# Will this change to a Trainium2 kernel pass its check?

The kernel runs 3 model parts in a row (gemma, jetmoe, whisper) on the 8 cores of one Trainium2 chip. It is written with Tile and Bass and kept as a source tree under src/, which a build step joins into one file. The check builds it, runs it in the instruction-level simulator with the race detector on, and compares the outputs with a reference. The source before the change passes.

## The change

~~~diff
--- a/src/jetmoe/body.py
+++ b/src/jetmoe/body.py
@@ -5,7 +5,7 @@
 from src.common.sync import section, shift_code
 from src.jetmoe.combine import finish_sums, hand_on, send_rows, start_sums
 from src.jetmoe.config import (
-    AHEAD, BATCHES, COMPLETE, DOWN, E, LAST, N_GROUPS, N_PIECES, SEND_BEHIND, SENDS, TB,
+    AHEAD, BATCHES, COMPLETE, DOWN, E, LAST, N_GROUPS, N_PIECES, SEND_BEHIND, SENDS, SHARED_AT, TB,
 )
 from src.jetmoe.dispatch import (
     evacuate_gathered, evacuate_half, evacuate_tile, gather_tile, norm_scales, slot_scales_prepare, sum_squares,
@@ -13,13 +13,12 @@
 )
 from src.jetmoe.down import copy_rows, cut_windows, down_pieces, turn_windows
 from src.jetmoe.overflow import recompute_dense
-from src.jetmoe.plan import LATE
+from src.jetmoe.plan import DOWN_BANKS, LATE
 from src.jetmoe.route import load_slots_in_use, load_window_starts
-from src.jetmoe.routed import (
-    Projection, activate_gate, gate_projection, multiply_up, up_projection_rest, up_projection_start,
-)
+from src.jetmoe.routed import activate_gate, gate_projection, multiply_up, up_projection
 from src.jetmoe.shared import (
-    shared_activate, shared_gather_send, shared_products, shared_rows_exchange, shared_turn, take_shared_rows,
+    shared_activate, shared_down_bank, shared_down_products, shared_gather_send, shared_products, shared_rows_exchange,
+    shared_turn, take_shared_rows,
 )
 LEAP = {DVE: 22, ACT: 160, POOL: 203}
 def preload(k, function):
@@ -34,8 +33,8 @@
         "squares:0 transpose:0 gather:0 take:0",
         "transpose:1 gather:1 half:1:0:act half:1:1:dve squares:1 preload:silu",
         "products:0",
-        """norms:0:2 products:1 activate:0 activate:1 squares:2 transpose:2 gather:2 take:2 norms:2:3 products:2
-        turn:0 turn:1 activate:2""",
+        """norms:0:2 products:1 activate:0 activate:1 squares:2 transpose:2 gather:2 turn:0 turn:1 take:2 norms:2:3
+        products:2 activate:2""",
     )
     play(k, order[step], STAGES)
     if step == TB - 1:
@@ -48,36 +47,37 @@
     k.hidden += shared_gather_send(k, 1)
 def connect_hidden(k):
     k.hidden_tiles()
-    k.ex_hidden = open_exchange(k, [k.hs_all], 6, 0, "b", patient=False)
+    k.ex_hidden = open_exchange(k, [k.hs_all], 6, 1, "b", patient=False)
 def connect(k, following):
     k.received_tiles(following)
     remote = [k.s_recv, *k.y_recv, k.following]
     k.ex = open_exchange(k, remote, SENDS, 1, "a", patient=False)
 def shared_expert(k):
     play(k, "load_slots", STAGES)
-def gate_section(k, p):
+def gate_up_section(k, p):
     nc = k.nc
-    with section(k.tc, "gate") as done:
+    with section(k.tc, "gate_up") as done:
         k.shape_reg = nc.tensor.shape_register(0)
         nc.tensor.move_shape([k.shape_reg], [[(1, k.n_slots)]])
         shared_activate(k, TB - 1, p)
         gate_projection(k, p)
         activate_gate(k, p)
-        used = [k.hsT[-1], k.hs_last, k.sg_last, k.rstd, k.c.ident, k.sg, k.hT, k.rs_wide, k.pick, k.slot_rstd, *k.bank]
-        done(p.tile3, 4, *used, *k.ring.read())
-def up_start_section(k, p):
-    with section(k.tc, "up_start") as done:
-        p.up = Projection(k, p, 1)
-        up_projection_start(k, p)
-        done(p.started, 1, k.hT, *k.bank, *k.ring.read())
-def up_section(k, p):
-    with section(k.tc, "up") as done:
-        up_projection_rest(k, p)
+        up_projection(k, p)
+        multiply_up(k, p)
+        used = [k.hsT[-1], k.hs_last, k.sg_last, k.rstd, k.c.ident, k.rs_wide, k.pick, k.slot_rstd]
+        done(p.tile3, 4, *used, k.hid, *k.bank, *k.ring.read())
+        done(p.upped, N_BANKS, k.sg, k.hT)
+def down_start_section(k, p):
+    with section(k.tc, "down_start") as done:
+        p.down = Reader(k.ring, k.nc.tensor, p, 2 * N_PIECES, len(DOWN), P, spent=p.spent)
+        down_pieces(k, p, range(SHARED_AT))
+        k.nc.tensor.wait_ge(p.upped, N_BANKS)
+        for b in range(TB):
+            shared_down_products(k, p, b)
         take_shared_rows(k, p)
-        multiply_up(k, p)
-        done(p.sent, TB, k.s_send, k.hs_all, k.wsd)
-        done(p.summed, TB, k.hid, k.c.zeros, *k.bank, *k.ring.read())
-        done(p.upped, N_BANKS, k.sg, k.hT)
+        done(p.sent, TB, k.s_send, k.hs_all, k.wsd, *(shared_down_bank(k, b) for b in range(2)))
+        summing = [k.bank[b] for b, (first, _) in enumerate(DOWN_BANKS) if first < DOWN[0][3]]
+        done(p.summed, TB, k.hid, *summing, *k.ring.read())
 def down_section(k, p):
     with section(k.tc, "down") as done:
         for i, groups in enumerate(BATCHES):
@@ -85,8 +85,7 @@
         done(p.rows[N_GROUPS - 1], 2, k.yw, k.c.ident, k.hid, *k.bank)
         for n, i in enumerate(k.ring.last_pieces()):
             done(p.spent, n + 1, k.ring.slots[i % k.ring.n])
-        p.down = Reader(k.ring, k.nc.tensor, p, 2 * N_PIECES, len(DOWN), P, spent=p.spent)
-        down_pieces(k, p, range(0, COMPLETE[0] + 2))
+        down_pieces(k, p, range(SHARED_AT, COMPLETE[0] + 2))
         turn_windows(k, p, 0)
         turn_windows(k, p, 1)
         down_pieces(k, p, range(COMPLETE[0] + 2, len(DOWN)))
@@ -101,13 +100,12 @@
         k.nc.gpsimd.wait_ge(k.ring.freed, SEND_BEHIND)
 def routed_expert(k):
     p = k.p
-    gate_section(k, p)
+    gate_up_section(k, p)
     k.hidden += shared_gather_send(k, 2)
     load_window_starts(k)
-    up_start_section(k, p)
     for arrival in k.hidden:
         k.ex_hidden.arrive(arrival)
-    up_section(k, p)
+    down_start_section(k, p)
     k.free("hs_all")
 def overflow_check(k):
     flag = k.nc.values_load(k.flag[:], min_val=0, max_val=N_CORES * E + E)
@@ -115,6 +113,7 @@
         recompute_dense(k)
 def down_and_sums(k, between):
     shared_rows_exchange(k)
+    k.ex_hidden.settle()
     written = {DVE: k.hid, ACT: k.s_send, POOL: k.rstd}
     shift_code(k.nc, {which: (n, written[which]) for which, n in LEAP.items()})
     down_section(k, k.p)
--- a/src/jetmoe/config.py
+++ b/src/jetmoe/config.py
@@ -21,7 +21,7 @@
 N_PIECES = ND * F // PIECE
 BLOCKS_PER_PIECE = PIECE // P
 RING = 12
-UP_START = 11
+SHARED_AT = 4
 BANKWISE = 3
 GROUPS = ((0, 6), (6, 4), (10, 3), (13, 3))
 N_GROUPS = len(GROUPS)
--- a/src/jetmoe/layer.py
+++ b/src/jetmoe/layer.py
@@ -57,6 +57,6 @@
         return self.tile(name + "_last" * (i == LAST), f"{name}{i}", [P, 2, batch_width(i)])
 class Pipeline(Signals):
     def __init__(self, k):
-        names = ("started", "tile3", "scales", "gated", "silu", "scaled", "upped", "filled", "summed", "taken", "sent", "spent")
+        names = ("tile3", "scales", "gated", "silu", "scaled", "upped", "filled", "summed", "sent", "spent")
         super().__init__(k.sems, *names, **dict.fromkeys(("full", "cut", "turned", "rows"), N_GROUPS))
 
--- a/src/jetmoe/routed.py
+++ b/src/jetmoe/routed.py
@@ -3,10 +3,10 @@
 from src.common.ring import Reader, Sums, spans
 from src.common.sync import in_turn
 from src.jetmoe.config import (
-    BANKWISE, BLOCKS_PER_PIECE, CAP, ND, NF, N_PIECES, PER_BANK, STRIDE, TB, UP_START,
+    BANKWISE, BLOCKS_PER_PIECE, CAP, ND, NF, N_PIECES, PER_BANK, STRIDE, TB,
 )
 from src.jetmoe.dispatch import slot_scales
-from src.jetmoe.shared import shared_down_products, shared_turn
+from src.jetmoe.shared import shared_turn
 def slots_matmul(k, out, lhsT, rhs, first, **how):
     if not first:
         out, rhs = (ap.shape_from_register(k.shape_reg) for ap in (out, rhs))
@@ -23,8 +23,7 @@
             before.pop((j, f), lambda: None)()
             start, last = j == 0 and sums.opens(f), j == ND - 1
             mm = slots_matmul(k, sums[f], piece[:, ts(at, P)], k.hT[:, j, :], j == 0, start=start, stop=last)
-            sems = [p.started] if (self.phase, j, f) == (1, 0, 0) else []
-            self.reader.took(i, mm, *sems, *[p.filled] * (last and sums.completes(f)))
+            self.reader.took(i, mm, *[p.filled] * (last and sums.completes(f)))
         assert not before
 def hidden_sums(k):
     return Sums(k.bank, spans(NF, PER_BANK), CAP, STRIDE)
@@ -42,22 +41,11 @@
     projection.run(rows(3, 5, range(last)))
     wait(p.scales, 2)
     projection.run(rows(3, 5, (last,)) + rows(5, ND, range(NF)))
-def up_projection_start(k, p):
+def up_projection(k, p):
     wait = k.nc.tensor.wait_ge
     freed = {(0, PER_BANK * b): lambda b=b: wait(p.gated, b + 1) for b in range(N_BANKS)}
     order = [(j, f) for first, n in hidden_sums(k).spans for j in range(BANKWISE) for f in range(first, first + n)]
-    p.up.run(order + [(j, f) for j in range(BANKWISE, UP_START) for f in range(NF)], freed)
-def up_projection_rest(k, p):
-    for b in range(TB):
-        j = UP_START + b
-        p.up.run([(j, f) for f in range(NF - 1)])
-        if b:
-            k.nc.tensor.wait_ge(p.sent, b)
-        p.up.run([(j, NF - 1)])
-        shared_down_products(k, p, b)
-    j = UP_START + TB
-    p.up.run([(j, f) for f in range(NF)], {(j, NF - 1): lambda: k.nc.tensor.wait_ge(p.sent, TB)})
-    p.up.run([(j, f) for j in range(UP_START + TB + 1, ND) for f in range(NF)])
+    Projection(k, p, 1).run(order + [(j, f) for j in range(BANKWISE, ND) for f in range(NF)], freed)
 def activate_gate(k, p):
     sums, nc = hidden_sums(k), k.nc
     def scale(dst, src):
--- a/src/jetmoe/shared.py
+++ b/src/jetmoe/shared.py
@@ -45,30 +45,27 @@
     nj, tokens, mine = P // 16, slice(*HIDDEN[n]), k.hsT[n]
     return [
         k.ex_hidden.everyone(
-            k.hs_all[:, js, tokens], src, "R (j i) f -> S (R i) j f", sizes={"j": js.stop - js.start}, tracked=False,
-            later=True,
+            k.hs_all[:, js, tokens], src, "R (j i) f -> S (R i) j f", sizes={"j": js.stop - js.start}, later=True,
         )
         for src, js in ((mine[:, 0, :], slice(0, nj)), (mine[0:FSB, 1, :], slice(nj, FSJ)))
     ]
-def shared_down_place(k):
-    return k.bank[N_BANKS - 1][:, 512 - DSL : 512]
+def shared_down_bank(k, b):
+    return k.bank[N_BANKS - 2 + b % 2]
+def shared_down_place(k, b):
+    return shared_down_bank(k, b)[:, ts(b // 2, DSL)]
 def shared_down_products(k, p, b):
+    if b >= 2:
+        k.nc.tensor.wait_ge(p.sent, b - 1)
     for j in range(FSJ):
         mm = k.nc.tensor.matmul(
-            shared_down_place(k), k.hs_all[:, j, ts(b, P)], k.wsd[:, j, :],
-            start=False, stop=j == FSJ - 1, skip_group_check=True,
+            shared_down_place(k, b), k.hs_all[:, j, ts(b, P)], k.wsd[:, j, :],
+            start=b < 2 and j == 0, stop=j == FSJ - 1, skip_group_check=True,
         )
         p(mm, *[p.summed] * (j == FSJ - 1))
 def take_shared_rows(k, p):
-    nc = k.nc
     for b in range(TB):
-        nc.scalar.wait_ge(p.summed, b + 1)
-        copy = take(nc, ACT, k.s_send[:, b, :], shared_down_place(k))
-        if b < TB - 1:
-            copy.then_inc(p.taken, 1)
-            nc.scalar.wait_ge(p.taken, b + 1)
-            copy = nc.scalar.activation(shared_down_place(k), k.c.zero_columns(DSL), AF.Copy)
-        copy.then_inc(p.sent, 1)
+        k.nc.scalar.wait_ge(p.summed, b + 1)
+        take(k.nc, ACT, k.s_send[:, b, :], shared_down_place(k, b)).then_inc(p.sent, 1)
 def shared_rows_exchange(k):
     rows = k.s_recv[:].rearrange("m (r f) -> m r f", r=N_CORES)
     k.ex.everyone(rows, k.s_send[:], rearrange="R (S i) b f -> S (i b) R f")
~~~

## Review

The change moves the shared down products from the up section into a new down_start section and drops tracked=False from the sends into hs_all. This read of src/jetmoe/body.py is to show the order of sections and exchanges around those lines.

~~~text
$ cat -n src/jetmoe/body.py | sed -n '1,80p'
1	from src.common.exchange import open_exchange
2	from src.common.hw import ACT, AF, DVE, N_BANKS, N_CORES, P, POOL
3	from src.common.order import play
4	from src.common.ring import Reader
5	from src.common.sync import section, shift_code
6	from src.jetmoe.combine import finish_sums, hand_on, send_rows, start_sums
7	from src.jetmoe.config import (
8	    AHEAD, BATCHES, COMPLETE, DOWN, E, LAST, N_GROUPS, N_PIECES, SEND_BEHIND, SENDS, TB,
9	)
10	from src.jetmoe.dispatch import (
11	    evacuate_gathered, evacuate_half, evacuate_tile, gather_tile, norm_scales, slot_scales_prepare, sum_squares,
12	    transpose_tile,
13	)
14	from src.jetmoe.down import copy_rows, cut_windows, down_pieces, turn_windows
15	from src.jetmoe.overflow import recompute_dense
16	from src.jetmoe.plan import LATE
17	from src.jetmoe.route import load_slots_in_use, load_window_starts
18	from src.jetmoe.routed import (
19	    Projection, activate_gate, gate_projection, multiply_up, up_projection_rest, up_projection_start,
20	)
21	from src.jetmoe.shared import (
22	    shared_activate, shared_gather_send, shared_products, shared_rows_exchange, shared_turn, take_shared_rows,
23	)
24	LEAP = {DVE: 22, ACT: 160, POOL: 203}
25	def preload(k, function):
26	    k.nc.scalar.preload_act_table(dict(silu=AF.Silu)[function])
27	STAGES = dict(
28	    preload=preload, squares=sum_squares, transpose=transpose_tile, gather=gather_tile, take=evacuate_tile, half=evacuate_half,
29	    norms=norm_scales, prepare_scales=slot_scales_prepare, gathered=evacuate_gathered,
30	    products=shared_products, activate=shared_activate, turn=shared_turn, load_slots=load_slots_in_use,
31	)
32	def early_tiles(k, step):
33	    order = (
34	        "squares:0 transpose:0 gather:0 take:0",
35	        "transpose:1 gather:1 half:1:0:act half:1:1:dve squares:1 preload:silu",
36	        "products:0",
37	        """norms:0:2 products:1 activate:0 activate:1 squares:2 transpose:2 gather:2 take:2 norms:2:3 products:2
38	        turn:0 turn:1 activate:2""",
39	    )
40	    play(k, order[step], STAGES)
41	    if step == TB - 1:
42	        k.hidden = shared_gather_send(k, 0)
43	def last_tile(k):
44	    order = """
45	        squares:3 transpose:3 gather:3 half:3:0:dve norms:3:4 half:3:1:dve turn:2 products:3 gathered prepare_scales
46	    """
47	    play(k, order, STAGES)
48	    k.hidden += shared_gather_send(k, 1)
49	def connect_hidden(k):
50	    k.hidden_tiles()
51	    k.ex_hidden = open_exchange(k, [k.hs_all], 6, 0, "b", patient=False)
52	def connect(k, following):
53	    k.received_tiles(following)
54	    remote = [k.s_recv, *k.y_recv, k.following]
55	    k.ex = open_exchange(k, remote, SENDS, 1, "a", patient=False)
56	def shared_expert(k):
57	    play(k, "load_slots", STAGES)
58	def gate_section(k, p):
59	    nc = k.nc
60	    with section(k.tc, "gate") as done:
61	        k.shape_reg = nc.tensor.shape_register(0)
62	        nc.tensor.move_shape([k.shape_reg], [[(1, k.n_slots)]])
63	        shared_activate(k, TB - 1, p)
64	        gate_projection(k, p)
65	        activate_gate(k, p)
66	        used = [k.hsT[-1], k.hs_last, k.sg_last, k.rstd, k.c.ident, k.sg, k.hT, k.rs_wide, k.pick, k.slot_rstd, *k.bank]
67	        done(p.tile3, 4, *used, *k.ring.read())
68	def up_start_section(k, p):
69	    with section(k.tc, "up_start") as done:
70	        p.up = Projection(k, p, 1)
71	        up_projection_start(k, p)
72	        done(p.started, 1, k.hT, *k.bank, *k.ring.read())
73	def up_section(k, p):
74	    with section(k.tc, "up") as done:
75	        up_projection_rest(k, p)
76	        take_shared_rows(k, p)
77	        multiply_up(k, p)
78	        done(p.sent, TB, k.s_send, k.hs_all, k.wsd)
79	        done(p.summed, TB, k.hid, k.c.zeros, *k.bank, *k.ring.read())
80	        done(p.upped, N_BANKS, k.sg, k.hT)
~~~

Lines 1 to 80 show gate_section, up_start_section and up_section with their done calls. The diff replaces the up projection split in src/jetmoe/routed.py by one function that never waits for hs_all. Which semaphores does multiply_up wait on and increment, and which banks do gate and up sums use, as read in the source before the change?

~~~text
$ cat -n src/jetmoe/routed.py | sed -n '1,80p'
1	from src.common.hw import AF, ALU, N_BANKS, P, ts
2	from src.common.products import combine
3	from src.common.ring import Reader, Sums, spans
4	from src.common.sync import in_turn
5	from src.jetmoe.config import (
6	    BANKWISE, BLOCKS_PER_PIECE, CAP, ND, NF, N_PIECES, PER_BANK, STRIDE, TB, UP_START,
7	)
8	from src.jetmoe.dispatch import slot_scales
9	from src.jetmoe.shared import shared_down_products, shared_turn
10	def slots_matmul(k, out, lhsT, rhs, first, **how):
11	    if not first:
12	        out, rhs = (ap.shape_from_register(k.shape_reg) for ap in (out, rhs))
13	    return k.nc.tensor.matmul(out, lhsT, rhs, skip_group_check=True, **how)
14	class Projection:
15	    def __init__(self, k, p, phase):
16	        self.k, self.p, self.phase, self.sums = k, p, phase, hidden_sums(k)
17	        self.reader = Reader(k.ring, k.nc.tensor, p, phase * N_PIECES, N_PIECES, P)
18	    def run(self, order, before=()):
19	        k, p, sums, before = self.k, self.p, self.sums, dict(before)
20	        for j, f in order:
21	            i, at = divmod(j * NF + f, BLOCKS_PER_PIECE)
22	            piece = self.reader.piece(i)
23	            before.pop((j, f), lambda: None)()
24	            start, last = j == 0 and sums.opens(f), j == ND - 1
25	            mm = slots_matmul(k, sums[f], piece[:, ts(at, P)], k.hT[:, j, :], j == 0, start=start, stop=last)
26	            sems = [p.started] if (self.phase, j, f) == (1, 0, 0) else []
27	            self.reader.took(i, mm, *sems, *[p.filled] * (last and sums.completes(f)))
28	        assert not before
29	def hidden_sums(k):
30	    return Sums(k.bank, spans(NF, PER_BANK), CAP, STRIDE)
31	def gate_projection(k, p):
32	    last, wait = NF - 1, k.nc.tensor.wait_ge
33	    projection = Projection(k, p, 0)
34	    def rows(first, end, blocks):
35	        return [(j, f) for j in range(first, end) for f in blocks]
36	    projection.run(rows(0, 2, range(last)))
37	    shared_turn(k, TB - 1, p)
38	    projection.run(rows(2, 3, range(last)))
39	    wait(p.tile3, 4)
40	    projection.run(rows(0, 3, (last,)))
41	    slot_scales(k, p, k.bank[N_BANKS - 1][:, STRIDE : STRIDE + CAP])
42	    projection.run(rows(3, 5, range(last)))
43	    wait(p.scales, 2)
44	    projection.run(rows(3, 5, (last,)) + rows(5, ND, range(NF)))
45	def up_projection_start(k, p):
46	    wait = k.nc.tensor.wait_ge
47	    freed = {(0, PER_BANK * b): lambda b=b: wait(p.gated, b + 1) for b in range(N_BANKS)}
48	    order = [(j, f) for first, n in hidden_sums(k).spans for j in range(BANKWISE) for f in range(first, first + n)]
49	    p.up.run(order + [(j, f) for j in range(BANKWISE, UP_START) for f in range(NF)], freed)
50	def up_projection_rest(k, p):
51	    for b in range(TB):
52	        j = UP_START + b
53	        p.up.run([(j, f) for f in range(NF - 1)])
54	        if b:
55	            k.nc.tensor.wait_ge(p.sent, b)
56	        p.up.run([(j, NF - 1)])
57	        shared_down_products(k, p, b)
58	    j = UP_START + TB
59	    p.up.run([(j, f) for f in range(NF)], {(j, NF - 1): lambda: k.nc.tensor.wait_ge(p.sent, TB)})
60	    p.up.run([(j, f) for j in range(UP_START + TB + 1, ND) for f in range(NF)])
61	def activate_gate(k, p):
62	    sums, nc = hidden_sums(k), k.nc
63	    def scale(dst, src):
64	        by_slot = k.slot_rstd[:].rearrange("p (a s) -> p a s", a=1).to_broadcast(list(dst.shape))
65	        return lambda: combine(nc, dst, src, by_slot, ALU.mult)
66	    def silu(values):
67	        return lambda: nc.scalar.activation(values, values, AF.Silu)
68	    gates = [k.sg[:, first : first + n, :] for first, n in sums.spans]
69	    in_turn(p.filled, [(nc.vector, scale(gate, sums.all_of(b)), p.gated) for b, gate in enumerate(gates)])
70	    in_turn(p.gated, [(nc.scalar, silu(gate), p.silu) for gate in gates])
71	    in_turn(p.silu, [(nc.vector, scale(gate, gate), p.scaled) for gate in gates])
72	def multiply_up(k, p):
73	    sums = hidden_sums(k)
74	    k.nc.vector.wait_ge(p.scaled, N_BANKS)
75	    def multiply(b, first, n):
76	        blocks = slice(first, first + n)
77	        return lambda: combine(k.nc, k.hid[:, blocks, :], sums.all_of(b), k.sg[:, blocks, :], ALU.mult)
78	    in_turn(p.filled, [(k.nc.vector, multiply(b, *span), p.upped) for b, span in enumerate(sums.spans)], N_BANKS)
~~~

The diff to src/jetmoe/shared.py moves the shared down place to the last two banks and adds a wait on p.sent. What do shared_turn, shared_activate and the exchange senders in this file touch and wait for?

~~~text
$ cat -n src/jetmoe/shared.py | sed -n '1,80p'
1	from src.common.hw import ACT, AF, ALU, BF16, N_BANKS, N_CORES, P, ts
2	from src.common.products import accumulate, take, transpose_all
3	from src.jetmoe.config import DSL, FSA, FSB, FSJ, FSL, HIDDEN, ND, TB
4	def shared_bank(k, b):
5	    return k.bank[(0, 7)[b % 2]]
6	def shared_products(k, b):
7	    out = shared_bank(k, b)[:, 0 : 2 * FSL].rearrange("p (n f) -> p n f", n=2)
8	    k.products.append(accumulate(k.nc, out, [(k.xT[:, j, ts(b, P)], k.ws[:, :, j, :]) for j in range(ND)]))
9	def shared_activate(k, b, p=None):
10	    nc, bank = k.nc, shared_bank(k, b)
11	    rs = k.rstd[:, b : b + 1]
12	    def by_block(ap):
13	        return ap.rearrange("p (i j) -> p j i", j=FSJ)
14	    sg, hs = (k.sg_s, k.hs[b]) if p is None else (k.sg_last, k.hs_last)
15	    act = nc.scalar.activation(sg[:], bank[:, 0:FSL], AF.Silu, scale=rs)
16	    if p is not None:
17	        act.then_inc(p.tile3, 1)
18	        nc.vector.wait_ge(p.tile3, 1)
19	    mult = nc.vector.scalar_tensor_tensor(
20	        hs[:].rearrange("p (j i) -> p j i", j=FSJ), by_block(bank[:, FSL : 2 * FSL]), rs, by_block(sg[:]),
21	        ALU.mult, ALU.mult,
22	    )
23	    if p is not None:
24	        mult.then_inc(p.tile3, 1)
25	def turned_place(k, b):
26	    bank, at = ((7, 0), (7, 2 * P), (0, 0), (7, 0))[b]
27	    return k.bank[bank][:].bitcast(BF16)[:, at : at + 2 * P]
28	def shared_turn(k, b, p=None):
29	    nc, tb, hs = k.nc, turned_place(k, b), k.hs[b] if p is None else k.hs_last
30	    if p is not None:
31	        nc.tensor.wait_ge(p.tile3, 2)
32	    turn = transpose_all(
33	        nc, k.c.ident[:], [(tb[:, 0:P], hs[:, 0:FSA]), (tb[0:FSB, P : 2 * P], hs[:, FSA:FSL])]
34	    )
35	    if p is not None:
36	        turn.then_inc(p.tile3, 1)
37	        nc.scalar.wait_ge(p.tile3, 3)
38	    n = next(n for n, (_, last) in enumerate(HIDDEN) if b * P < last)
39	    mine, at = k.hsT[n], slice(b * P - HIDDEN[n][0], (b + 1) * P - HIDDEN[n][0])
40	    take(nc, ACT, mine[:, 0, at], tb[:, 0:P])
41	    copy = take(nc, ACT, mine[0:FSB, 1, at], tb[0:FSB, P : 2 * P])
42	    if p is not None:
43	        copy.then_inc(p.tile3, 1)
44	def shared_gather_send(k, n):
45	    nj, tokens, mine = P // 16, slice(*HIDDEN[n]), k.hsT[n]
46	    return [
47	        k.ex_hidden.everyone(
48	            k.hs_all[:, js, tokens], src, "R (j i) f -> S (R i) j f", sizes={"j": js.stop - js.start}, tracked=False,
49	            later=True,
50	        )
51	        for src, js in ((mine[:, 0, :], slice(0, nj)), (mine[0:FSB, 1, :], slice(nj, FSJ)))
52	    ]
53	def shared_down_place(k):
54	    return k.bank[N_BANKS - 1][:, 512 - DSL : 512]
55	def shared_down_products(k, p, b):
56	    for j in range(FSJ):
57	        mm = k.nc.tensor.matmul(
58	            shared_down_place(k), k.hs_all[:, j, ts(b, P)], k.wsd[:, j, :],
59	            start=False, stop=j == FSJ - 1, skip_group_check=True,
60	        )
61	        p(mm, *[p.summed] * (j == FSJ - 1))
62	def take_shared_rows(k, p):
63	    nc = k.nc
64	    for b in range(TB):
65	        nc.scalar.wait_ge(p.summed, b + 1)
66	        copy = take(nc, ACT, k.s_send[:, b, :], shared_down_place(k))
67	        if b < TB - 1:
68	            copy.then_inc(p.taken, 1)
69	            nc.scalar.wait_ge(p.taken, b + 1)
70	            copy = nc.scalar.activation(shared_down_place(k), k.c.zero_columns(DSL), AF.Copy)
71	        copy.then_inc(p.sent, 1)
72	def shared_rows_exchange(k):
73	    rows = k.s_recv[:].rearrange("m (r f) -> m r f", r=N_CORES)
74	    k.ex.everyone(rows, k.s_send[:], rearrange="R (S i) b f -> S (i b) R f")
~~~

The new down_start section names DOWN_BANKS, DOWN and SHARED_AT. Where over src are the down plan, its banks and the changed names defined and used, and does any user of the removed names UP_START, started or taken remain?

~~~text
$ grep -rnE 'DOWN_BANKS|\bDOWN\b|UP_START|started|taken|zero_columns|shared_down|ex_hidden|p\.spent|SHARED_AT' src
src/jetmoe/down.py:5:from src.jetmoe.config import CAP, COMPLETE, DOWN, GROUPS, NF, N_GROUPS, PER_BANK, STRIDE, WIN, in_batch
src/jetmoe/down.py:6:from src.jetmoe.plan import CUT_BANKS, DOWN_BANKS, TURN_BANKS
src/jetmoe/down.py:9:    return Sums(k.bank, DOWN_BANKS, CAP, STRIDE)
src/jetmoe/down.py:11:    _, rows, col, cols = DOWN[n]
src/jetmoe/down.py:18:        row, _, col, cols = DOWN[n]
src/jetmoe/down.py:34:    at, n = DOWN_BANKS[b]
src/jetmoe/body.py:8:    AHEAD, BATCHES, COMPLETE, DOWN, E, LAST, N_GROUPS, N_PIECES, SEND_BEHIND, SENDS, TB,
src/jetmoe/body.py:51:    k.ex_hidden = open_exchange(k, [k.hs_all], 6, 0, "b", patient=False)
src/jetmoe/body.py:72:        done(p.started, 1, k.hT, *k.bank, *k.ring.read())
src/jetmoe/body.py:87:            done(p.spent, n + 1, k.ring.slots[i % k.ring.n])
src/jetmoe/body.py:88:        p.down = Reader(k.ring, k.nc.tensor, p, 2 * N_PIECES, len(DOWN), P, spent=p.spent)
src/jetmoe/body.py:92:        down_pieces(k, p, range(COMPLETE[0] + 2, len(DOWN)))
src/jetmoe/body.py:109:        k.ex_hidden.arrive(arrival)
src/jetmoe/config.py:24:UP_START = 11
src/jetmoe/config.py:31:DOWN = [(r, 2, 0, 10) for r in range(0, 22, 2)] + [(r, min(5, 22 - r), 10, 6) for r in range(0, 22, 5)]
src/jetmoe/layer.py:60:        names = ("started", "tile3", "scales", "gated", "silu", "scaled", "upped", "filled", "summed", "taken", "sent", "spent")
src/jetmoe/shared.py:47:        k.ex_hidden.everyone(
src/jetmoe/shared.py:53:def shared_down_place(k):
src/jetmoe/shared.py:55:def shared_down_products(k, p, b):
src/jetmoe/shared.py:58:            shared_down_place(k), k.hs_all[:, j, ts(b, P)], k.wsd[:, j, :],
src/jetmoe/shared.py:66:        copy = take(nc, ACT, k.s_send[:, b, :], shared_down_place(k))
src/jetmoe/shared.py:68:            copy.then_inc(p.taken, 1)
src/jetmoe/shared.py:69:            nc.scalar.wait_ge(p.taken, b + 1)
src/jetmoe/shared.py:70:            copy = nc.scalar.activation(shared_down_place(k), k.c.zero_columns(DSL), AF.Copy)
src/jetmoe/plan.py:42:DOWN_BANKS = ((0, 3), (3, 3), (6, 2), (8, 2), (10, 3), (13, 3))
src/jetmoe/routed.py:6:    BANKWISE, BLOCKS_PER_PIECE, CAP, ND, NF, N_PIECES, PER_BANK, STRIDE, TB, UP_START,
src/jetmoe/routed.py:9:from src.jetmoe.shared import shared_down_products, shared_turn
src/jetmoe/routed.py:26:            sems = [p.started] if (self.phase, j, f) == (1, 0, 0) else []
src/jetmoe/routed.py:49:    p.up.run(order + [(j, f) for j in range(BANKWISE, UP_START) for f in range(NF)], freed)
src/jetmoe/routed.py:52:        j = UP_START + b
src/jetmoe/routed.py:57:        shared_down_products(k, p, b)
src/jetmoe/routed.py:58:    j = UP_START + TB
src/jetmoe/routed.py:60:    p.up.run([(j, f) for j in range(UP_START + TB + 1, ND) for f in range(NF)])
src/jetmoe/loads.py:6:from src.jetmoe.config import DOWN, DSL, E, FSJ, FSL, ND, N_PIECES, OWN, PIECE, ROWS, TB
src/jetmoe/loads.py:15:def load_shared_down(k):
src/jetmoe/loads.py:31:    return pieces + [Piece(v[:, r : r + nr, c * P : (c + nc) * P], (nr, nc * P)) for r, nr, c, nc in DOWN]
src/schedule.py:12:from src.jetmoe.loads import load_gates, load_shared, load_shared_down
src/schedule.py:68:            load_shared_down(moe)
src/common/products.py:54:        k.nc.tensor.matmul(out, k.c.zeros[:, 0:P], k.c.zero_columns(2 * ZEROS), start=True, stop=True)
src/common/arena.py:46:        taken = self.held.keys() & set(range(bank, bank + n))
(42 lines in all)
~~~

The grep listed DOWN at src/jetmoe/config.py line 31, DOWN_BANKS at src/jetmoe/plan.py line 42 and used in src/jetmoe/down.py lines 9 and 34; UP_START, started and taken remain in files the diff edits. Which banks do the early down pieces write, and what do they wait for?

~~~text
$ cat -n src/jetmoe/down.py | sed -n '1,80p'
1	import concourse.bass as bass
2	from src.common.hw import ACT, BF16, DVE, N_CORES, P, engine, ts
3	from src.common.products import take
4	from src.common.ring import Sums
5	from src.jetmoe.config import CAP, COMPLETE, DOWN, GROUPS, NF, N_GROUPS, PER_BANK, STRIDE, WIN, in_batch
6	from src.jetmoe.plan import CUT_BANKS, DOWN_BANKS, TURN_BANKS
7	from src.jetmoe.routed import slots_matmul
8	def down_sums(k):
9	    return Sums(k.bank, DOWN_BANKS, CAP, STRIDE)
10	def down_order(n):
11	    _, rows, col, cols = DOWN[n]
12	    groups = [GROUPS[g] for g in range(N_GROUPS) if COMPLETE[g] == n]
13	    spans = [range(first - col, first - col + count) for first, count in groups] or [range(cols)]
14	    return [(a, c) for span in spans for a in range(rows) for c in span]
15	def down_pieces(k, p, pieces):
16	    seen, sums = 0, down_sums(k)
17	    for n in pieces:
18	        row, _, col, cols = DOWN[n]
19	        piece = p.down.piece(n)
20	        ends = {sum(GROUPS[g]) - 1: p.full[g] for g in range(N_GROUPS) if COMPLETE[g] == n}
21	        for a, c in down_order(n):
22	            fb, blk = row + a, col + c
23	            need = max(sums.find(blk)[0], fb // PER_BANK) + 1
24	            if n <= COMPLETE[0] and need > seen:
25	                k.nc.tensor.wait_ge(p.upped, need)
26	                seen = need
27	            w, start, last = piece[:, ts(a * cols + c, P)], fb == 0 and sums.opens(blk), fb == NF - 1
28	            mm = slots_matmul(k, sums[blk], w, k.hid[:, fb, :], fb == 0, start=start, stop=last)
29	            p.down.took(n, mm, *([ends[blk]] if last and blk in ends else ()))
30	def cut_windows(k, p, g, which):
31	    if which not in CUT_BANKS[g]:
32	        return
33	    b, sums = CUT_BANKS[g][which], down_sums(k)
34	    at, n = DOWN_BANKS[b]
35	    engine(k.nc, which).wait_ge(p.full[g], 1)
36	    for c in range(N_CORES):
37	        src = sums.all_of(b)[:, :, bass.ds(k.start_of[c], WIN)].rearrange("p a (u r) -> p a u r", u=2)
38	        last = take(k.nc, which, k.yw[:, at : at + n, :, c, :], src)
39	    last.then_inc(p.cut[g], 1)
40	def turn_windows(k, p, g):
41	    nc = k.nc
42	    first, n = GROUPS[g]
43	    nc.tensor.wait_ge(p.cut[g], len(CUT_BANKS[g]))
44	    if g and TURN_BANKS[g] == TURN_BANKS[g - 1]:
45	        nc.tensor.wait_ge(p.rows[g - 1], 2)
46	    for u, b in enumerate(TURN_BANKS[g]):
47	        tb = k.bank[b][:].bitcast(BF16)
48	        for a in range(n):
49	            mm = nc.tensor.transpose(tb[:, ts(a, P)], k.yw[:, first + a, u].rearrange("p s r -> p (s r)"), k.c.ident[:])
50	            p(mm, *[p.turned[g]] * (a == n - 1))
51	def copy_rows(k, p, g, which):
52	    _, n = GROUPS[g]
53	    u = (DVE, ACT).index(which)
54	    engine(k.nc, which).wait_ge(p.turned[g], u + 1)
55	    i, at = in_batch(g)
56	    src, dst = k.bank[TURN_BANKS[g][u]][:].bitcast(BF16)[:, 0 : n * P], k.y_send[i][:, u, at : at + n * P]
57	    take(k.nc, which, dst, src).then_inc(p.rows[g], 1)
~~~

src/jetmoe/down.py lines 23 to 26 show that pieces up to COMPLETE[0] wait for p.upped at max of bank and fb//PER_BANK plus 1. The hazards are ring slots and p.spent, banks 6 and 7, and semaphore reuse after settle. The exchange is opened with 1 in place of 0 and gains settle in the change: what do arrive, tracked, later and patient do in src/common/exchange.py?

~~~text
$ cat -n src/common/exchange.py | sed -n '1,80p'
1	from concourse.kernels.custom_comms import collective
2	from src.common.hw import ALL, ALU, N_CORES, POOL
3	from src.common.topology import arms, increments_to_root
4	RING = 34
5	def open_exchange(k, outs, sends, lanes, stream, patient=True):
6	    program = k.program
7	    n = sends + lanes if program.exchanges else RING
8	    assert sends + lanes <= RING
9	    program.exchanges += 1
10	    block = k.tc.collective(replica_groups=ALL, shared_outs=[o[:] for o in outs], sems=n, stream=stream)
11	    return Exchange(k.tc, block, n - sends - lanes, sends, patient)
12	class Exchange:
13	    def __init__(self, tc, block, spare, sends, patient):
14	        self.tc, self.block, self.patient = tc, block, patient
15	        self.cc = block.__enter__()
16	        slots = list(self.cc.sems)[spare:]
17	        self.arrivals, self.lanes = slots[:sends], slots[sends:]
18	        self.unread = []
19	    def _begin(self, tracked):
20	        lane = None
21	        if tracked:
22	            lane = self.lanes.pop(0)
23	            self.lanes.append(lane)
24	            while self.patient and any(u[0] is lane for u in self.unread):
25	                self._settle_oldest()
26	        return self.arrivals.pop(0), lane
27	    def _sent(self, lane=None, count=0, srcs=()):
28	        if lane is not None:
29	            self.unread.append((lane, count, list(srcs)))
30	        if self.block is not None:
31	            self.block.__exit__(None, None, None)
32	            self.block = None
33	    def meet(self, *outs):
34	        self.cc.wait_entry_barrier(synchronizes=[o[:] for o in outs])
35	        self._sent()
36	    def everyone(self, dst, src, repeat=None, tracked=True, later=False, **pattern):
37	        arrived, lane = self._begin(tracked)
38	        if repeat is not None:
39	            pattern["repeat"] = repeat
40	        inc = self.cc.remote_dma_broadcast_einops(dst, src, remote_sem=arrived, local_sem=lane, **pattern)
41	        self._sent(lane, self.tc.nc.gpsimd.remote_dma_broadcast_local_sem_inc, [src])
42	        if later:
43	            return arrived, inc, dst
44	        self.arrive((arrived, inc, dst))
45	    def gather(self, dst, src):
46	        self.everyone(dst, src, _pattern("R p -> S p R", src))
47	    def gather_rows(self, dst, src):
48	        self.everyone(dst, src, _pattern("R p -> S (R p)", src))
49	    def gather_in_turn(self, dst, src):
50	        self.everyone(dst, src, _pattern("R i -> S (i R)", src))
51	    def scatter(self, dst, src, **how):
52	        return self.everyone(dst, src, rearrange=_pattern("R (S i) -> S i R", src), **how)
53	    def scatter_rows(self, dst, src, **how):
54	        sizes = dict(i=src.shape[0] // N_CORES)
55	        return self.everyone(dst, src, rearrange=_pattern("R (S i) -> S (R i)", src), sizes=sizes, **how)
56	    def scatter_blocks(self, dst, src, **how):
57	        i, blocks = src.shape[0] // N_CORES, src.rearrange("p (c f) -> p c f", c=N_CORES)
58	        return self.everyone(dst, blocks, rearrange="R (S i) c f -> S (c i) R f", sizes=dict(i=i), **how)
59	    def arrive(self, arrival):
60	        slot, inc, dst = arrival
61	        self.cc.wait_inc(slot, inc, acquire=[dst])
62	    def pair(self, moves, beside=()):
63	        arrived, lane = self._begin(True)
64	        share = 16 // len(moves(0))
65	        for core in arms(self.tc, [POOL]):
66	            self.cc.remote_dma_fused(
67	                [
68	                    core.transfer(core.rank ^ flip, range(n * share, (n + 1) * share), pieces, arrived)
69	                    for n, (flip, pieces) in enumerate(moves(core.rank % 2))
70	                ],
71	                local_sem=lane,
72	            )
73	            for issue in beside:
74	                issue(core)
75	        every = [piece for parity in range(2) for _, pieces in moves(parity) for piece in pieces]
76	        self._sent(lane, 16, [src for _, src in every])
77	        self.cc.wait_inc(arrived, 16, acquire=[dst for dst, _ in every])
78	    def to_root(self, parts, everyone=False):
79	        self.in_arms(self.sends_to_root(parts, everyone))
80	        self._sent()
~~~

Lines 5 to 45 show that 1 gives one lane, shared by six tracked sends, with each send listed in unread. settle lies beyond line 80: does it wait on the lane count correctly for six sends and release src there?

~~~text
$ cat -n src/common/exchange.py | sed -n '81,122p'
81	    def in_arms(self, issue):
82	        for core in arms(self.tc, [POOL]):
83	            issue(core)
84	    def sends_to_root(self, parts, everyone=False):
85	        arrivals = [self._begin(False)[0] for _ in parts]
86	        def issue(core):
87	            for arrived, (slot, src, landing) in zip(arrivals, parts):
88	                if core.rank or everyone:
89	                    how = dict(dma_engine_mask=core.engines_to(0), **core.target(0))
90	                    self.cc.remote_dma(slot(core.rank), src, remote_sem=arrived, local_sem=None, **how)
91	            for arrived, (slot, src, landing) in zip(arrivals, parts):
92	                if not core.rank:
93	                    self.cc.wait_inc(arrived, increments_to_root(everyone), acquire=landing)
94	        return issue
95	    def _settle_oldest(self):
96	        lane = self.unread[0][0]
97	        mine = [u for u in self.unread if u[0] is lane]
98	        self.unread = [u for u in self.unread if u[0] is not lane]
99	        srcs = [src for u in mine for src in u[2]]
100	        self.cc.wait_inc(lane, sum(u[1] for u in mine), acquire_for_writing=srcs, block_collective=True)
101	    def release(self, tile):
102	        while any(src.tensor.name == tile[:].tensor.name for u in self.unread for src in u[2]):
103	            self._settle_oldest()
104	    def settle(self):
105	        while self.unread:
106	            self._settle_oldest()
107	    @property
108	    def last_trigger(self):
109	        return self.cc.last_trigger
110	def _pattern(rows, src):
111	    free = " ".join("abc"[: len(src.shape) - 1])
112	    return f"{rows.replace(' ->', f' {free} ->')} {free}"
113	def sum_over_cores(tc, part, total):
114	    collective(tc, "AllReduce", ALU.add, ALL, ins=[part[:, :]], outs=[total[:, :]])
115	def gather_over_cores(tc, part, whole):
116	    collective(tc, "AllGather", ALU.bypass, ALL, ins=[part[:, :]], outs=[whole[:, :]])
117	def hand_over(exchange, x, rows, cols=slice(None)):
118	    assert rows.shape[0] * N_CORES == x.shape[0]
119	    exchange.gather_rows(x[:, cols], rows)
120	def hand_over_blocks(exchange, x, rows):
121	    i, blocks = x.shape[0] // N_CORES, x.rearrange("p (c f) -> p c f", f=rows.shape[1])
122	    exchange.everyone(blocks, rows, "R (c i) f -> S (R i) c f", sizes=dict(i=i))
~~~

Lines 95 to 106 show that settle sums the increments of all six sends on the lane and acquires their sources for writing. src/common/ring.py holds Reader and Sums, which the new section uses with spent before down_section registers its done calls. How does the ring count freed pieces, pick slots in read and last_pieces, and increment spent?

~~~text
$ cat -n src/common/ring.py | sed -n '1,72p'
1	from math import prod
2	from typing import NamedTuple
3	from src.common.sync import section
4	class Piece(NamedTuple):
5	    src: object
6	    shape: tuple
7	class Ring:
8	    def __init__(self, program, n, pieces):
9	        self.tc, self.nc, sems = program.tc, program.nc, program.sems
10	        self.fed, self.freed, self.issued = sems.ring("fed", n), sems.get("freed"), sems.get("issued")
11	        self.n, self.pieces, self.slots = n, list(pieces), {}
12	        self.used = {}
13	    def feed(self, name, numbers, after=None):
14	        sync = self.nc.sync
15	        with section(self.tc, name, after) as done:
16	            done(self.issued, 1, *(self.slots[slot] for slot in sorted({i % self.n for i in numbers})))
17	            sync.sem_inc(self.issued, 1)
18	            for i in numbers:
19	                if i >= self.n:
20	                    sync.wait_ge(self.freed, i - self.n + 1)
21	                src, shape = self.pieces[i]
22	                sync.dma_start(out=self._place(i, shape), in_=src).then_inc(self.fed[i % self.n], 16)
23	    def _place(self, i, shape):
24	        dst = self.slots[i % self.n][:, 0 : prod(shape)]
25	        return dst.rearrange("p (a d) -> p a d", a=shape[0]) if len(shape) == 2 else dst
26	    def wait(self, engine, i):
27	        engine.wait_ge(self.fed[i % self.n], 16 * (i // self.n + 1))
28	    def piece(self, i):
29	        self.used[i % self.n] = self.slots[i % self.n]
30	        return self.slots[i % self.n]
31	    def read(self):
32	        used, self.used = list(self.used.values()), {}
33	        return used
34	    def has_later(self, i):
35	        return i + self.n < len(self.pieces)
36	    def last_pieces(self):
37	        return [i for i in range(len(self.pieces)) if not self.has_later(i)]
38	class Sums:
39	    def __init__(self, banks, spans, width, stride):
40	        self.banks, self.spans, self.width, self.stride = banks, spans, width, stride
41	    def find(self, n):
42	        return next((b, n - first) for b, (first, count) in enumerate(self.spans) if first <= n < first + count)
43	    def opens(self, n):
44	        return self.find(n)[1] == 0
45	    def completes(self, n):
46	        b, place = self.find(n)
47	        return place == self.spans[b][1] - 1
48	    def __getitem__(self, n):
49	        b, place = self.find(n)
50	        return self.banks[b][:, place * self.stride : place * self.stride + self.width]
51	    def all_of(self, b):
52	        columns = self.banks[b][:, 0 : self.spans[b][1] * self.stride]
53	        return columns.rearrange("p (a s) -> p a s", s=self.stride)[:, :, 0 : self.width]
54	def spans(count, per_bank):
55	    return [(first, min(per_bank, count - first)) for first in range(0, count, per_bank)]
56	class Reader:
57	    def __init__(self, ring, engine, signal, first, pieces, block, spent=None):
58	        self.ring, self.engine, self.signal, self.first, self.spent = ring, engine, signal, first, spent
59	        self.left = [prod(ring.pieces[first + n].shape) // block for n in range(pieces)]
60	        self.waited = 0
61	    def piece(self, n):
62	        while self.waited <= n:
63	            self.ring.wait(self.engine, self.first + self.waited)
64	            self.waited += 1
65	        return self.ring.piece(self.first + n)
66	    def took(self, n, instruction, *sems):
67	        self.left[n] -= 1
68	        if self.left[n] == 0:
69	            sems = [*sems, self.ring.freed]
70	            if self.spent is not None and not self.ring.has_later(self.first + n):
71	                sems.append(self.spent)
72	        self.signal(instruction, *sems)
~~~

src/common/ring.py shows DOWN pieces below index 4 have a later piece when the ring has 12 slots and DOWN 16 entries, so p.spent starts at piece 4. src/jetmoe/config.py line 31 gives DOWN; the other constants decide the counts. What are N_GROUPS, COMPLETE, NF, PER_BANK, STRIDE, CAP, DSL, FSJ, TB, SENDS and SEND_BEHIND?

~~~text
$ cat -n src/jetmoe/config.py | sed -n '1,54p'
1	from src.common.hw import EIGHT, N_CORES, P
2	T = 512
3	TB = T // P
4	D = 2048
5	ND = D // P
6	E = 8
7	F = 2816
8	NF = F // P
9	FS = 1408
10	FSL = FS // N_CORES
11	FSA, FSB = P, FSL - P
12	OWN = T // N_CORES
13	ROWS = OWN // TB
14	EPS = 1e-5
15	CAP = 168
16	WIN = 32
17	STRIDE = 170
18	PER_BANK = 3
19	UNIT = 2048
20	PIECE = 2 * UNIT
21	N_PIECES = ND * F // PIECE
22	BLOCKS_PER_PIECE = PIECE // P
23	RING = 12
24	UP_START = 11
25	BANKWISE = 3
26	GROUPS = ((0, 6), (6, 4), (10, 3), (13, 3))
27	N_GROUPS = len(GROUPS)
28	BATCHES = ((0,), (1,), (2, 3))
29	AHEAD, LAST = (0, 1), 2
30	IN_SBUF = (2, 4, 6)
31	DOWN = [(r, 2, 0, 10) for r in range(0, 22, 2)] + [(r, min(5, 22 - r), 10, 6) for r in range(0, 22, 5)]
32	COMPLETE = (10, 10, 15, 15)
33	SEND_BEHIND = 2 * N_PIECES + COMPLETE[0] + 1
34	FSJ = FSL // 16
35	HIDDEN = ((0, 2 * P), (2 * P, 3 * P), (3 * P, T))
36	DSL = D // N_CORES
37	SENDS = 1 + len(BATCHES) + 2
38	def batch_columns(i):
39	    first, (last, n) = GROUPS[BATCHES[i][0]][0], GROUPS[BATCHES[i][-1]]
40	    return slice(first * P, (last + n) * P)
41	def batch_width(i):
42	    return batch_columns(i).stop - batch_columns(i).start
43	def in_batch(g):
44	    i = next(i for i, groups in enumerate(BATCHES) if g in groups)
45	    return i, GROUPS[g][0] * P - batch_columns(i).start
46	def input_shard_spec() -> dict[str, tuple]:
47	    return {
48	        "w_gate": (EIGHT, None, None),
49	        "w_up": (EIGHT, None, None),
50	        "w_down": (EIGHT, None, None),
51	        "w_sg": (None, EIGHT),
52	        "w_su": (None, EIGHT),
53	        "w_sd": (None, EIGHT),
54	    }
~~~

The reordered early tiles are a new hazard: which banks do gather, take, transpose and half use, beside bank 7 of turn 0 and 1?

~~~text
$ cat -n src/jetmoe/dispatch.py | sed -n '1,54p'
1	from src.common.hw import ACT, ALU, BF16, DVE, F32, P, ts
2	from src.common.norms import power, square_sum
3	from src.common.products import accumulate, take, take_blocks, take_scaled, transpose_all
4	from src.common.ring import Sums, spans
5	from src.common.vectors import feature_blocks, split_high_low
6	from src.jetmoe.config import CAP, D, EPS, ND, PER_BANK, STRIDE, TB
7	def sum_squares(k, b):
8	    junk = k.hT[:].rearrange("p j s -> p (j s)")[:, 0:D]
9	    square_sum(k.nc, k.x[b], k.ssq[:, b : b + 1], junk)
10	def norm_scales(k, first, end):
11	    tiles = slice(first, end)
12	    k.nc.vector.tensor_scalar(
13	        out=k.ssq[:, tiles], in0=k.ssq[:, tiles], scalar1=1.0 / D, scalar2=EPS, op0=ALU.mult, op1=ALU.add
14	    )
15	    power(k.nc, k.rstd[:, tiles], k.ssq[:, tiles], k.c.minus_half[:].to_broadcast([P, end - first]))
16	def half_bank(k, h):
17	    return k.bank[(0, 7)[h]][:].bitcast(BF16).rearrange("p (j t) -> p j t", j=ND // 2)
18	def transpose_tile(k, b):
19	    x = feature_blocks(k.x[b], ND)
20	    transpose_all(k.nc, k.c.ident[:], [(half_bank(k, j // 8)[:, j % 8, :], x[:, j, :]) for j in range(ND)])
21	def evacuate_tile(k, b):
22	    for h in range(2):
23	        evacuate_half(k, b, h, "dve")
24	def evacuate_half(k, b, h, who):
25	    js, which = ts(h, ND // 2), dict(act=ACT, dve=DVE)[who]
26	    take_blocks(k.nc, which, k.xT[:, js, ts(b, P)], half_bank(k, h), k.gT[:, js], wide=which == DVE)
27	def gathered(k):
28	    return Sums(k.bank[1:], spans(ND + 2, PER_BANK), CAP, STRIDE)
29	def spare_columns(k):
30	    return gathered(k)[ND + 1]
31	def gather_tile(k, b):
32	    sums, x = gathered(k), feature_blocks(k.x[b], ND)
33	    for j in range(ND):
34	        k.picked = k.nc.tensor.matmul(
35	            sums[j], x[:, j, :], k.pick[:, b, :],
36	            start=b == 0 and sums.opens(j), stop=b == TB - 1, skip_group_check=True,
37	        )
38	def slot_scales_prepare(k):
39	    terms = [k.small(name, [P, TB]) for name in ("rs_hi", "rs_lo")]
40	    split_high_low(k.nc, [term[:] for term in terms], k.rstd[:])
41	    k.rs_wide = k.small("rs_wide", [P, 2, TB, P])
42	    for n, term in enumerate(terms):
43	        take(k.nc, DVE, k.rs_wide[:, n], term[:].rearrange("p (b o) -> p b o", o=1).to_broadcast([P, TB, P]))
44	    k.slot_rstd = k.small("slot_rstd", [P, CAP], F32)
45	def slot_scales(k, p, out):
46	    pairs = [(k.rs_wide[:, n // TB, n % TB, :], k.pick[:, n % TB, :]) for n in range(2 * TB)]
47	    accumulate(k.nc, out, pairs, start=False, skip_group_check=True).then_inc(p.scales, 1)
48	    k.nc.vector.wait_ge(p.scales, 1)
49	    take(k.nc, DVE, k.slot_rstd[:], out).then_inc(p.scales, 1)
50	def evacuate_gathered(k):
51	    sums = gathered(k)
52	    for j in range(ND):
53	        which = (DVE, ACT)[sums.find(j)[0] % 2]
54	        take_scaled(k.nc, which, k.hT[:, j, :], sums[j], k.gT[:, j : j + 1])
~~~

The open hazard now weighing most is bank 7: dispatch.py lines 16 to 20 put transpose 2 into banks 0 and 7, and shared.py line 26 puts turns 0 and 1 into bank 7, which the change issues before take 2. The bank 7 hazard depends on whether the strings in early_tiles run strictly left to right. How does play in src/common/order.py walk its stages, and could it interleave or reorder them?

~~~text
$ cat -n src/common/order.py | sed -n '1,34p'
1	def run(steps, count=None):
2	    while count is None or count > 0:
3	        try:
4	            next(steps)
5	        except StopIteration:
6	            return
7	        if count is not None:
8	            count -= 1
9	def play(k, order, stages, steps=(), background=None):
10	    for word in order.split():
11	        name, *args = word.rstrip("*-").split(":")
12	        if name in steps:
13	            run(steps[name], None if word.endswith("*") else 1)
14	        elif background is not None and name in background.units:
15	            background.unit(name, load=not word.endswith("-"))
16	        else:
17	            stages[name](k, *(int(arg) if arg.isdigit() else arg for arg in args))
18	class Background:
19	    def __init__(self, stream, units, reads):
20	        self.stream, self.units, self.reads = stream, units, reads
21	        self.evacuate, self.pending, self.last = None, None, None
22	        self.loads, self.rate = [], 1
23	    def unit(self, name, load=True):
24	        assert self.pending not in self.reads(name), (self.pending, name)
25	        last, evacuate = self.units.pop(name)()
26	        self.settle()
27	        self.evacuate, self.pending, self.last = evacuate, name, last or self.last
28	        if self.loads and load:
29	            self.stream.behind(self.loads[: self.rate], self.last)
30	            del self.loads[: self.rate]
31	    def settle(self):
32	        if self.evacuate:
33	            self.evacuate()
34	        self.evacuate, self.pending = None, None
~~~

play in src/common/order.py lines 9 to 17 runs words left to right. The writes of turn and transpose pass through transpose_all, and the copies through take and take_blocks. Do these add any wait or bank switch that would keep take 2 ahead of the turns?

~~~text
$ cat -n src/common/products.py | sed -n '1,54p'
1	from src.common.constants import ZEROS
2	from src.common.hw import ACT, AF, ALU, BF16, DVE, P, engine
3	def accumulate(nc, out, pairs, start=True, stop=True, **how):
4	    pairs = list(pairs)
5	    for n, (lhsT, rhs) in enumerate(pairs):
6	        last = nc.tensor.matmul(out, lhsT, rhs, start=start and n == 0, stop=stop and n == len(pairs) - 1, **how)
7	    return last
8	def product(nc, out, lhsT, rhs, **how):
9	    return accumulate(nc, out, [(lhsT, rhs)], **how)
10	def transpose_all(nc, ident, moves):
11	    for dst, src in moves:
12	        last = nc.tensor.transpose(dst, src, ident)
13	    return last
14	def take(nc, which, dst, src):
15	    if which == ACT:
16	        return nc.scalar.copy(out=dst, in_=src)
17	    return engine(nc, which).tensor_copy(dst, src)
18	def take_scaled(nc, which, dst, src, scale):
19	    if which == ACT:
20	        return nc.scalar.mul(dst, src, scale)
21	    return engine(nc, which).tensor_scalar_mul(dst, src, scale)
22	def take_shifted(nc, which, dst, src, bias, scale=None):
23	    if which == ACT:
24	        scale = 1.0 if scale is None else scale
25	        return nc.scalar.activation(out=dst, in_=src, func=AF.Identity, bias=bias, scale=scale)
26	    if scale is None:
27	        return nc.vector.tensor_scalar(out=dst, in0=src, scalar1=bias, scalar2=None, op0=ALU.add)
28	    return nc.vector.tensor_scalar(out=dst, in0=src, scalar1=scale, scalar2=bias, op0=ALU.mult, op1=ALU.add)
29	def take_blocks(nc, which, dst, src, gain, bias=None, wide=False):
30	    if wide:
31	        columns = gain.rearrange("p (j t) -> p j t", t=1).to_broadcast(list(src.shape))
32	        combine(nc, dst, src, columns, ALU.mult)
33	        return
34	    for j in range(src.shape[1]):
35	        if bias is None:
36	            take_scaled(nc, which, dst[:, j, :], src[:, j, :], gain[:, j : j + 1])
37	        else:
38	            take_shifted(nc, which, dst[:, j, :], src[:, j, :], bias[:, j : j + 1], gain[:, j : j + 1])
39	def combine(nc, dst, a, b, op):
40	    return nc.vector.tensor_tensor(out=dst, in0=a, in1=b, op=op)
41	def scaled_sum(nc, dst, a, scale, b, op=ALU.add, **more):
42	    return nc.vector.scalar_tensor_tensor(out=dst, in0=a, scalar=scale, in1=b, op0=ALU.mult, op1=op, **more)
43	def turned(k, use, srcs, turn=0):
44	    rows, cols = srcs[0].shape
45	    ps = k.psum(use, [cols, len(srcs), rows], BF16, turn)
46	    transpose_all(k.nc, k.c.ident[0:rows, 0:rows], [(ps[:, j, :], src) for j, src in enumerate(srcs)])
47	    return ps
48	def turn_into(k, dst, use, srcs, which=DVE, turn=0):
49	    return take(k.nc, which, dst, turned(k, use, srcs, turn)[:])
50	def keep_warm(k, n, bank=None, into=None):
51	    ps = into if into is not None else k.psum(bank, [P, 2 * ZEROS])
52	    out = ps[:, 0 : 2 * ZEROS].rearrange("p (a n) -> p a n", a=2)
53	    for _ in range(n):
54	        k.nc.tensor.matmul(out, k.c.zeros[:, 0:P], k.c.zero_columns(2 * ZEROS), start=True, stop=True)
~~~

transpose_all and take add no wait or bank choice, so the turns land before take 2. The bank 7 order rests on dispatch.py lines 16 to 26, shared.py lines 25 to 41 and order.py lines 9 to 17. Does the changed kernel build and run, and do its outputs differ from the reference?

## Verdict

1. The change merges gate and up, moves the shared down products behind four down pieces, tracks the hidden sends on one lane, and puts turn:0 and turn:1 before take:2.
2. Ring: 2*11+16=38 pieces and 12 slots make piece 26, DOWN index 4, the first without a successor (ring.py 34-37), so SHARED_AT=4 agrees with p.spent.
3. Banks 6 and 7: the new wait for p.upped at 8 precedes the shared products; columns of DSL=256 fit twice in 512; p.sent guards reuse of a bank. Pieces 0 to 3 write banks 0 to 3 behind p.upped (down.py 23-26).
4. Lane: settle waits for the sum of the six sends with block_collective (exchange.py 95-106). How Tile treats done was not read and stays open.
5. Bank 7, early tiles: transpose 2 fills banks 0 and 7 (dispatch.py 16-20). Turns 0 and 1 write bank 7, bf16 columns 0 to 512 (shared.py 26-34). Before, take:2 emptied bank 7 first. Now play runs the turns first (order.py 10-17), and no wait or second buffer keeps the old data.
6. take:2 then copies turned hidden values into xT blocks 8 to 11 of token tile 2. Products 2 reads that xT (shared.py 8), so the shared rows of those tokens are wrong. The accesses are finite, written and likely ordered by Tile, so no race is likely; the outputs likely miss the reference.

Forecast: wrong values.

## The check

~~~text
tile_stack_gemma_jetmoe_whisper_b.py: 50 modules, 3218 lines
Relative error of output 0 in the simulator: 8.000e-03
Relative error of output 1 in the simulator: 9.647e-02
Relative error of output 2 in the simulator: 1.020e-02
E   AssertionError: relative error 9.646510e-02 > 2e-2 in output 1
E   assert 0.09646510000351868 < 0.02
1 failed
~~~

## Finding the cause

The run built and finished, and output 1 missed with relative error 9.646510e-02 against 2e-2, which agrees with the bank 7 overwrite. The edit puts both turns behind take:2 and keeps them ahead of products:2. Does output 1 then return below 2e-2?

The message names output 1, the JetMoE output, with relative error 9.646510e-02 above 2e-2; nothing stopped the run. transpose:2 writes blocks 8 to 15 of token tile 2 into bank 7 (dispatch.py 16-20). The changed string in early_tiles of src/jetmoe/body.py issues turn:0 and turn:1 before take:2. turned_place gives both turns bank 7, bf16 columns 0 to 256 and 256 to 512 (shared.py 25-27). With 128 columns per block, these lie over blocks 8 to 11. play issues words left to right (order.py 9-17), so take:2 copies turned hidden values into xT, and products:2 multiplies them. The old string had take:2 and products:2 before both turns.

~~~diff
--- a/src/jetmoe/body.py
+++ b/src/jetmoe/body.py
@@ -33,7 +33,7 @@
         "squares:0 transpose:0 gather:0 take:0",
         "transpose:1 gather:1 half:1:0:act half:1:1:dve squares:1 preload:silu",
         "products:0",
-        """norms:0:2 products:1 activate:0 activate:1 squares:2 transpose:2 gather:2 turn:0 turn:1 take:2 norms:2:3
+        """norms:0:2 products:1 activate:0 activate:1 squares:2 transpose:2 gather:2 take:2 turn:0 turn:1 norms:2:3
         products:2 activate:2""",
     )
     play(k, order[step], STAGES)
~~~

The check likely passes. take:2 reads bank 7 before the turns overwrite it, and products:2 goes to bank 0, so the turns may stay ahead of it. The error of output 1 likely falls below 2e-2, near the 8.000e-03 of output 0.

~~~text
tile_stack_gemma_jetmoe_whisper_b.py: 50 modules, 3218 lines
Relative error of output 0 in the simulator: 8.000e-03
Relative error of output 1 in the simulator: 9.048e-03
Relative error of output 2 in the simulator: 1.020e-02
1 passed
~~~

## Why

In early_tiles of src/jetmoe/body.py the change issued turn:0 and turn:1 between gather:2 and take:2. transpose:2 puts blocks 8 to 15 of token tile 2 into bank 7 (dispatch.py lines 16 to 20), and the turns write parts of bf16 columns 0 to 512 of that bank (shared.py lines 25 to 34), over parts of blocks 8 to 11. take:2 then brought turned hidden values into xT, which products:2 reads. Output 1 missed with 9.646510e-02 against 2e-2; moving both turns behind take:2, with the rest of the change kept, gave 9.048e-03 and a pass. The runs do not separate one turn from the other.

In the source before the change and in the version that passed, take:2 was issued ahead of turn:0 and turn:1; in the version that failed, after them.

Read before the verdict: src/jetmoe/body.py:1-80, src/jetmoe/routed.py:1-80, src/jetmoe/shared.py:1-80, src/jetmoe/down.py:1-80, src/common/exchange.py:1-80, src/common/exchange.py:81-122, src/common/ring.py:1-72, src/jetmoe/config.py:1-54, src/jetmoe/dispatch.py:1-54, src/common/order.py:1-34, src/common/products.py:1-54.
